# Will this change to a Trainium2 kernel pass its check?

The kernel runs 3 model parts in a row (gptneo, difft, gpt2xl) on the 8 cores of one Trainium2 chip. It is written with Tile and Bass and kept as a source tree under src/, which a build step joins into one file. The check builds it, runs it in the instruction-level simulator with the race detector on, and compares the outputs with a reference. The source before the change passes.

## The change

~~~diff
--- /dev/null
+++ b/src/common/chunks.py
@@ -0,0 +1,24 @@
+PARTS = {2048: ((12, 0), (4, 1536)), 1536: ((12, 0),), 1600: ((16, 0),)}
+def pieces(width, chunks):
+    out, at = [], 0
+    for n, first in PARTS[width]:
+        lo, hi = max(at, chunks.start), min(at + n, chunks.stop)
+        if lo < hi:
+            out.append((lo, hi, at, n, first))
+        at += n
+    return out
+def columns(rows, width, chunks):
+    p = width // sum(n for n, _ in PARTS[width])
+    for lo, hi, at, n, first in pieces(width, chunks):
+        yield lo, hi, rows[:, first : first + n * p].rearrange("t (p c) -> t c p", c=n)[:, lo - at : hi - at, :]
+def chunk(rows, width, c):
+    return next(columns(rows, width, range(c, c + 1)))[2][:, 0, :]
+def matrix(dst, src, width):
+    p = width // sum(n for n, _ in PARTS[width])
+    return [
+        (dst[:, lo:hi, :], src[first : first + n * p, :].rearrange("(p c) n -> p c n", c=n)) for lo, hi, _, n, first in pieces(width, range(0, 99))
+    ]
+def vector(dst, src, width):
+    p = width // sum(n for n, _ in PARTS[width])
+    return [(dst[:, lo:hi], src[first : first + n * p].rearrange("(p c) -> p c", c=n)) for lo, hi, _, n, first in pieces(width, range(0, 99))]
+
--- a/src/common/consts.py
+++ b/src/common/consts.py
@@ -41,31 +41,39 @@
     dve.tensor_copy(out=m.cb[:], in_=m.cst[:]).then_inc(s.cst_v, 1)
     for eng in (k.pe, k.act, k.pool):
         eng.wait_ge(s.cst_v, 2)
-    columns(k, 0, m.vrow0[:], [J["g_a"], J["b_a"]], m.vc1[:, :32])
+    for v in ("g_a", "b_a"):
+        landed(dve, k, J[v])
+    dve.tensor_copy(out=m.vc1[:, :32], in_=m.vb1[:, :32]).then_inc(s.cst_v, 1)
     for eng in (k.act, dve):
         eng.wait_ge(s.cst_v, 3)
 def vectors(k, at, n, i):
-    m = k.m
-    x = lambda *names: [J["x_" + v] for v in names]
-    calls = (
-        None, (m.vrow1, [J[v] for v in ("b_o", "g_m", "b_m", "b_down", "b_up")], m.vc1[:, 32:]), (m.vrow2, [J["d_g_a"], J["d_g_m"]], m.vc2[:]),
-        (m.lamr, [J["lam"]], m.lamc[:]), (m.vrow3, x("g_a", "b_a", "b_o", "g_m", "b_m", "b_down"), m.vc3[:]),
-        (m.vrow4, x("b_q", "b_k", "b_v", "b_up"), m.vc4[:]), (m.vrow5, x("b_last"), m.vc5[:]),
-    )
-    columns(k, i, calls[i][0][:], *calls[i][1:])
+    m, dve = k.m, k.dve
+    if i == 0:
+        x = [J["x_" + v] for v in ("g_a", "b_a", "b_o", "g_m", "b_m", "b_down")]
+        for j in (*(J[f"{v}{h}"] for v in ("b_o", "g_m", "b_m", "b_down") for h in range(2)), J["d_g_a"], J["d_g_m"], *x):
+            landed(dve, k, j)
+        dve.tensor_copy(out=m.vc1[:, 32:96], in_=m.vb1[:, 32:])
+        dve.tensor_copy(out=m.vc2[:], in_=m.vb2[:])
+        dve.tensor_copy(out=m.vc3[:], in_=m.vb3[:])
+        return
+    rows, names, out = (
+        (m.vrow1, ("b_up",), m.vc1[:, 96:]), (m.lamr, ("lam",), m.lamc[:]), (m.vrow4, ("x_b_q", "x_b_k", "x_b_v", "x_b_up"), m.vc4[:]),
+        (m.vrow5, ("x_b_last",), m.vc5[:]),
+    )[i - 1]
+    columns(k, i, rows[:], [J[v] for v in names], out)
 def settle(k, at, n):
     landed(k.dve, k, J["x_core"])
     k.dve.tensor_copy(out=k.m.selown[:], in_=k.m.x_core[:, : k.m.selown.shape[1]]).then_inc(k.s.cst_v, 1)
     for eng in (k.pe, k.act, k.pool, k.dve):
-        eng.wait_ge(k.s.cst_v, 10)
+        eng.wait_ge(k.s.cst_v, 8)
 def columns(k, i, rows, loaded, out):
     n, width = rows.shape
     for j in loaded:
         landed(k.pe, k, j)
-    if i:
+    if i > 1:
         k.pe.wait_ge(k.s.cst_v, 2 + i)
     ps = k.bank[7][:].bitcast(BF16)[:width, :n]
     k.pe.transpose(ps, rows, k.m.identb[:n, :n]).then_inc(k.s.cst_pe, 1)
-    k.dve.wait_ge(k.s.cst_pe, i + 1)
+    k.dve.wait_ge(k.s.cst_pe, i)
     k.dve.tensor_copy(out=out, in_=ps).then_inc(k.s.cst_v, 1)
 
--- a/src/common/own.py
+++ b/src/common/own.py
@@ -1,3 +1,4 @@
+from src.common.chunks import chunk
 from src.common.ctx import ACT, ALU, AX
 PE, DVE, NORM = 2, 10, 3
 TABLE = "natural_log_exp_and_others"
@@ -8,7 +9,8 @@
     if q >= 2:
         k.dve.wait_ge(sent, 16 * (q // 2))
     return h, sent
-def fold(k, e, rx, parts, sel, p, chunks, a, alone=False):
+def fold(k, e, rx, parts, sel, width, chunks, a, alone=False):
+    p = width // chunks
     pe, s = k.pe, k.s
     pe.wait_ge(*rx)
     if e:
@@ -17,7 +19,7 @@
     out = k.bank[7][:p, : chunks * n * a].rearrange("p (c t) -> p c t", c=chunks)
     for t, rows in enumerate(parts):
         for c in range(chunks):
-            last = pe.matmul(out[:, c, t * a : t * a + a], rows[:, c * p : c * p + p], sel, start=True, stop=True)
+            last = pe.matmul(out[:, c, t * a : t * a + a], chunk(rows, width, c), sel, start=True, stop=True)
     last.then_inc(s.ex_pe, PE if alone else 1)
     return out
 def add(k, e, out, psum, res, alone=False):
--- a/src/common/rows.py
+++ b/src/common/rows.py
@@ -1,4 +1,5 @@
 from src.common import exchange
+from src.common.chunks import columns
 from src.common.ctx import ACT, BF16, G
 def evacuate(k, n, out, width, after=()):
     b = n % G
@@ -32,7 +33,10 @@
             eng.wait_ge(*pair)
         eng.wait_ge(s.gfull[b], n // G + 1)
         copy = eng.tensor_copy if n % 2 else eng.copy
-        copy(out=out[:tok, c0 * p : (c0 + here) * p], in_=bank[:tok, : here * p]).then_inc(s.gfree[b], 1)
+        src = bank[:tok, : here * p].rearrange("t (c p) -> t c p", p=p)
+        for lo, hi, dst in columns(out[:tok, :], chunks * p, range(c0, c0 + here)):
+            last = copy(out=dst, in_=src[:, lo - c0 : hi - c0, :])
+        last.then_inc(s.gfree[b], 1)
         n += 1
     return n
 def publish(k, at, n, i, yT, e, dst):
--- a/src/difft/exchange.py
+++ b/src/difft/exchange.py
@@ -29,7 +29,7 @@
     m, s = k.m, k.s
     e, tok = E[f"p{g}"], tokens(g)
     x = m.res[:, :C, tok]
-    ps = own.fold(k, e, (getattr(s, f"a2a_p{g}"), exchange.SENDERS), recv(k, g), m.sel16, 128, C, A)
+    ps = own.fold(k, e, (getattr(s, f"a2a_p{g}"), exchange.SENDERS), recv(k, g), m.sel16, D, C, A)
     own.add(k, e, x, ps, m.y0T[:, :C, tok])
     own.sums(k, e, Q[f"p{g}"], x, 128, C, mean=False)
 def attn_norm(k, at, n, g, load):
@@ -38,6 +38,6 @@
     m, s = k.m, k.s
     e = E[f"e{g}"]
     t0, t1 = GROUPS[g][0] * A, (GROUPS[g][-1] + 1) * A
-    ps = own.fold(k, e, (getattr(s, f"a2a_e{g}"), exchange.SENDERS), recv(k, g), m.sel16, 128, C, A, alone=True)
+    ps = own.fold(k, e, (getattr(s, f"a2a_e{g}"), exchange.SENDERS), recv(k, g), m.sel16, D, C, A, alone=True)
     own.add(k, e, m.y1T[:, :, t0:t1], ps, m.res[:, :C, tokens(g)], alone=True)
 
--- a/src/difft/plan.py
+++ b/src/difft/plan.py
@@ -36,19 +36,20 @@
     return getattr(k.m, f"{name}_{2 - i % 2 if i else 0}")
 def small(k):
     i, m = k.ins, k.m
-    row = lambda name, at: Load("d_" + name, m.vrow2[at : at + C, :], i["difft_" + name].rearrange("(c p) -> c p", p=128))
-    return [row("g_a", 0), row("g_m", C), Load("lam", m.lamr[:], i["difft_lam"][:, :])]
-def matrix(k, name, p=128):
-    return k.ins["difft_w_" + name].rearrange("(c p) n -> p c n", p=p)
+    col = lambda name, at: Load("d_" + name, m.vb2[:, at : at + C], i["difft_" + name].rearrange("(p c) -> p c", c=C))
+    return [col("g_a", 0), col("g_m", C), Load("lam", m.lamr[:], i["difft_lam"][:, :])]
+def matrix(k, name):
+    return k.ins["difft_w_" + name].rearrange("(p c) n -> p c n", c=C)
 def attention_loads(k, gate):
     i, m = k.ins, k.m
+    gate = [*gate, (k.s.ag_h2, 16)]
     turn = lambda name, j, half: Load(f"{name}{half}", m.csr[:, j, :, half, :], i["difft_" + name].rearrange("(t p) f -> p t f", p=128), gate)
     return [
         turn("cos", 0, 0), turn("cos", 0, 1), turn("sin", 1, 0), turn("sin", 1, 1), Load("g_h", m.ghr[:], i["difft_g_h"][:].partition_broadcast(128), gate),
-        *(Load("d_w" + n, getattr(m, "d_w" + n)[:], matrix(k, n), gate) for n in "qkv"), Load("d_wo", m.d_wo[:], matrix(k, "o", E), gate),
+        *(Load("d_w" + n, getattr(m, "d_w" + n)[:], matrix(k, n), gate) for n in "qkv"), Load("d_wo", m.d_wo[:], k.ins["difft_w_o"].rearrange("(c p) n -> p c n", p=E), gate),
     ]
 def gate_loads(k, gate):
     return [Load("d_gate", k.m.d_gate[:], matrix(k, "mgate"), gate), Load("d_up", k.m.d_up[:], matrix(k, "mup"), gate)]
 def down_load(k, gate):
-    return [Load("d_dn", k.m.d_dn[:], matrix(k, "mdown"), [*gate, (k.s.ag_i2, 16)])]
+    return [Load("d_dn", k.m.d_dn[:], k.ins["difft_w_mdown"].rearrange("(c p) n -> p c n", p=128), [*gate, (k.s.ag_i2, 16)])]
 
--- a/src/gpt2xl/enter.py
+++ b/src/gpt2xl/enter.py
@@ -1,4 +1,5 @@
 from src.common import exchange, own, rows
+from src.common.chunks import chunk
 from src.common.ctx import ACT, ALU, G
 from src.gpt2xl.config import A, B, B_A, B_O, C, D, G_A, P
 from src.order import E
@@ -38,12 +39,12 @@
         pe.wait_ge(s.gfree[b], (n + half) // G)
         for j in range(8):
             c = half * 8 + j
-            last = pe.matmul(k.bank[b][:P, j * B : j * B + B], m.x3n[:, c * P : c * P + P], m.selx, start=True, stop=True)
+            last = pe.matmul(k.bank[b][:P, j * B : j * B + B], chunk(m.x3n[:], D, c), m.selx, start=True, stop=True)
         last.then_inc(s.gfull[b], 1)
     b = (n + 2) % G
     pe.wait_ge(s.gfree[b], (n + 2) // G)
     for c in range(C):
-        last = pe.matmul(k.bank[b][:P, c * A : c * A + A], m.x3[:, c * P : c * P + P], m.selown[:], start=True, stop=True)
+        last = pe.matmul(k.bank[b][:P, c * A : c * A + A], chunk(m.x3[:], D, c), m.selown[:], start=True, stop=True)
     last.then_inc(s.gfull[b], 1)
     cols = lambda first, n, w: m.vc3[:, first : first + n].unsqueeze(2).to_broadcast([P, n, w])
     for half in range(2):
--- a/src/gpt2xl/exchange.py
+++ b/src/gpt2xl/exchange.py
@@ -5,7 +5,7 @@
 def attn_out(k, at, n):
     m, s = k.m, k.s
     e, q, x = E["x0"], Q["x0"], m.x_own[:]
-    ps = own.fold(k, e, (s.a2a_x0, exchange.SENDERS), [m.x_recv[:]], m.sel6, P, C, A)
+    ps = own.fold(k, e, (s.a2a_x0, exchange.SENDERS), [m.x_recv[:]], m.sel6, D, C, A)
     own.add(k, e, x, ps, x)
     own.sums(k, e, q, x, P, C, mean=True)
     own.rstd(k, e, q, A, P, D, True, False)
@@ -18,7 +18,7 @@
 def fold_out(k, at, n):
     m, s = k.m, k.s
     e = E["x1"]
-    ps = own.fold(k, e, (s.a2a_x1, exchange.SENDERS), [m.x_recv[:]], m.sel6, P, C, A, alone=True)
+    ps = own.fold(k, e, (s.a2a_x1, exchange.SENDERS), [m.x_recv[:]], m.sel6, D, C, A, alone=True)
     k.dve.wait_ge(s.f_r, 1)
     own.add(k, e, m.y2T[:], ps, m.x_own[:], alone=True)
 
--- a/src/gpt2xl/plan.py
+++ b/src/gpt2xl/plan.py
@@ -37,7 +37,7 @@
     own = lambda v: vec(v)[bass.ds(k.pid * STEP, COLS)].rearrange("(c p) -> c p", p=128)
     return [
         Load("x_core", m.x_core[:], k.nc.inline_tensor(core_table(), name="core_table")[bass.ds(k.pid * 128, 128), :]),
-        *(Load("x_" + v, m.vrow3[j * C : j * C + C, :], vec(v).rearrange("(c p) -> c p", p=P)) for j, v in enumerate(("g_a", "b_a", "b_o", "g_m", "b_m", "b_down"))),
+        *(Load("x_" + v, m.vb3[:, j * C : j * C + C], vec(v).rearrange("(p c) -> p c", c=C)) for j, v in enumerate(("g_a", "b_a", "b_o", "g_m", "b_m", "b_down"))),
         *(Load("x_" + v, m.vrow4[2 * j : 2 * j + 2, :], own(v)) for j, v in enumerate(("b_q", "b_k", "b_v"))),
         Load("x_b_up", m.vrow4[6:VECS4, :], vec("b_up")[: HID - LAST].rearrange("(c p) -> c p", p=128)),
         Load("x_b_last", m.vrow5[:], vec("b_up")[HID - LAST :].rearrange("(c p) -> c p", c=1)),
@@ -48,7 +48,7 @@
 def tall(name, dst, src, gate):
     return [Load(name, dst[:96], src[:96], gate), Load(name + "_4", dst[96:], src[96:], gate)]
 def rows(k, name):
-    return k.ins["gpt2xl_w_" + name].rearrange("(c p) n -> p c n", p=P)
+    return k.ins["gpt2xl_w_" + name].rearrange("(p c) n -> p c n", c=C)
 def qkv_loads(k, gate):
     return [ld for n in "qkv" for ld in tall("x_w" + n, getattr(k.m, "x_w" + n)[:], rows(k, n)[:, :, bass.ds(k.pid * STEP, COLS)], gate)]
 def out_load(k, gate):
--- a/src/gptneo/exchange.py
+++ b/src/gptneo/exchange.py
@@ -16,7 +16,7 @@
     if e == 0:
         k.pe.wait_ge(s.res, 2)
         k.dve.wait_ge(s.res, 2)
-    ps = own.fold(k, e, (getattr(s, f"a2a_o{g}"), exchange.SENDERS), [m.recv[:, t, :] for t in GROUPS[g]], m.sel16, 128, C, A)
+    ps = own.fold(k, e, (getattr(s, f"a2a_o{g}"), exchange.SENDERS), [m.recv[:, t, :] for t in GROUPS[g]], m.sel16, D, C, A)
     own.add(k, e, x, ps, x)
     own.sums(k, e, q, x, 128, C, mean=True)
 def attn_norm(k, at, n, g, load):
--- a/src/gptneo/norm_in.py
+++ b/src/gptneo/norm_in.py
@@ -1,6 +1,6 @@
 from src.common.ctx import ACT, ALU, BF16, G
 from src.common.stream import landed
-from src.gptneo.config import B_A, G_A
+from src.gptneo.config import B_A, C, G_A
 from src.loads import J
 def stats(k, at, n, t):
     m, s, act, dve = k.m, k.s, k.act, k.dve
@@ -36,7 +36,7 @@
     bank = k.bank[b][:].bitcast(BF16)
     for j in range(8):
         c = half * 8 + j
-        last = pe.transpose(bank[:, j * 128 : j * 128 + 128], m.xn[:, c * 128 : c * 128 + 128], m.identb[:])
+        last = pe.transpose(bank[:, j * 128 : j * 128 + 128], m.xn[:].rearrange("t (p c) -> t c p", c=C)[:, c, :], m.identb[:])
     last.then_inc(s.gfull[b], 1)
     eng = k.dve if half else k.act
     eng.wait_ge(s.gfull[b], n // G + 1)
--- a/src/gptneo/out.py
+++ b/src/gptneo/out.py
@@ -1,12 +1,12 @@
 from src.common import exchange, own
-from src.gptneo.config import A, C, GROUPS
+from src.gptneo.config import A, C, D, GROUPS
 from src.gptneo.exchange import tokens
 from src.order import E
 def fold(k, g):
     m, s = k.m, k.s
     e = E[f"d{g}"]
     tok = tokens(g)
-    ps = own.fold(k, e, (getattr(s, f"a2a_d{g}"), exchange.SENDERS), [m.recv[:, t, :] for t in GROUPS[g]], m.sel16, 128, C, A)
+    ps = own.fold(k, e, (getattr(s, f"a2a_d{g}"), exchange.SENDERS), [m.recv[:, t, :] for t in GROUPS[g]], m.sel16, D, C, A)
     k.dve.wait_ge(s.res, 3 + g)
     own.add(k, e, m.y0T[:, :, tok], ps, m.res[:, :, tok])
 
--- a/src/gptneo/own_in.py
+++ b/src/gptneo/own_in.py
@@ -1,6 +1,7 @@
+from src.common.chunks import chunk
 from src.common.ctx import ALU, BF16
 from src.common.stream import landed
-from src.gptneo.config import A, B_O, C, T
+from src.gptneo.config import A, B_O, D, T
 from src.loads import J
 def load(k, at, n, half):
     m, s, pe, dve = k.m, k.s, k.pe, k.dve
@@ -12,7 +13,7 @@
     ps = k.bank[7][:].bitcast(BF16)[:, : 8 * T * A].rearrange("p (c t) -> p c t", c=8)
     for j in range(8):
         c = half * 8 + j
-        last = pe.transpose(ps[:, j, :], m.xrow[: T * A, c * 128 : c * 128 + 128], m.identb[: T * A, : T * A])
+        last = pe.transpose(ps[:, j, :], chunk(m.xrow[: T * A, :], D, c), m.identb[: T * A, : T * A])
     last.then_inc(s.res_pe, 1)
     dve.wait_ge(s.res_pe, half + 1)
     bias = m.vc1[:, B_O + half * 8 : B_O + half * 8 + 8].unsqueeze(2).to_broadcast([128, 8, T * A])
--- a/src/gptneo/plan.py
+++ b/src/gptneo/plan.py
@@ -1,9 +1,9 @@
 from concourse import bass
-from src.common import arena
+from src.common import arena, chunks
 from src.common.ctx import BF16, F32
 from src.common.stream import Load
-from src.gptneo.config import A, C, D, E, H, M, T, VECS
-VECTORS = ("g_a", "b_a", "b_o", "g_m", "b_m", "b_down", "b_up")
+from src.gptneo.config import A, C, D, E, H, M, T
+VECTORS = ("b_o", "g_m", "b_m", "b_down")
 def front(k, at):
     return arena.row(
         k, at,
@@ -20,20 +20,25 @@
     return arena.row(k, up, ("up", [128, C, M * 128], BF16)), arena.row(k, down, ("dn", [128, M, D], BF16))
 def loads(k, consts):
     i, m = k.ins, k.m
-    w = lambda name: i["gptneo_" + name].rearrange("(c p) n -> p c n", p=128)
-    x = i["gptneo_x"]
+    name = lambda v: i["gptneo_" + v]
+    x = name("x")
     xt = lambda t, gate=(): Load(f"x{t}", (m.xin0, m.xin1)[t % 2][:], x[t * 128 : t * 128 + 128, :], gate)
     read = lambda t: [(k.s.ln_v, 3 * t + 3)]
-    at = lambda j: m.vrow0[j * C : j * C + C, :] if j < 2 else m.vrow1[(j - 2) * C : min(j * C + C, VECS) - 2 * C, :]
-    vec = {v: Load(v, at(j), i["gptneo_" + v].rearrange("(c p) -> c p", p=128)) for j, v in enumerate(VECTORS)}
-    up = [Load(f"up{h}", m.up[:, 8 * h : 8 * h + 8, :], w("w_up")[:, 8 * h : 8 * h + 8, :]) for h in range(2)]
+    qkv = {v: Load(v, getattr(m, v)[:], name("w_" + v[1]).rearrange("(p c) n -> p c n", c=C)) for v in ("wq", "wk", "wv")}
     first = [
-        xt(0), *consts, vec["g_a"], vec["b_a"], Load("wq", m.wq[:], w("w_q")), xt(1), Load("wk", m.wk[:], w("w_k")), Load("wv", m.wv[:], w("w_v"))
+        xt(0), *consts, *(Load(v, m.vb1[:, j * C : j * C + C], name(v).rearrange("(p c) -> p c", c=C)) for j, v in enumerate(("g_a", "b_a"))),
+        qkv["wq"], xt(1), qkv["wk"], qkv["wv"],
     ]
+    vectors = [
+        Load(f"{v}{h}", dst, src) for j, v in enumerate(VECTORS, 2) for h, (dst, src) in enumerate(chunks.vector(m.vb1[:, j * C : j * C + C], name(v), D))
+    ]
+    up = [Load(f"up{h}", dst, src) for h, (dst, src) in enumerate(chunks.matrix(m.up[:], name("w_up"), D))]
+    down = name("w_down").rearrange("(c p) n -> p c n", p=128)
     rest = lambda small: [
         *(Load(f"own{t}", m.xrow[t * A : t * A + A, :], x[bass.ds(k.pid * A + t * 128, A), :]) for t in range(T)),
-        *(vec[v] for v in VECTORS[2:]), xt(2, read(0)), Load("wo", m.wo[:], w("w_o")), *small, xt(3, read(1)), *up, xt(4, read(2)),
-        *(Load(f"dn{h}", m.dn[:, 4 * h : 4 * h + 4, :], w("w_down")[:, 4 * h : 4 * h + 4, :], [(k.s.a2a_o0, 16)]) for h in range(2)),
+        xt(2, read(0)), Load("wo", m.wo[:], name("w_o").rearrange("(c p) n -> p c n", p=128)), *vectors,
+        Load("b_up", m.vrow1[:], name("b_up").rearrange("(c p) -> c p", p=128)), *small, xt(3, read(1)), *up, xt(4, read(2)),
+        *(Load(f"dn{h}", m.dn[:, 4 * h : 4 * h + 4, :], down[:, 4 * h : 4 * h + 4, :], [(k.s.a2a_o0, 16)]) for h in range(2)),
     ]
     return first, rest
 
--- a/src/layout.py
+++ b/src/layout.py
@@ -24,11 +24,10 @@
         ("res", [128, neo.C, neo.T * neo.A], F32), ("y0T", [128, neo.C, neo.T * neo.A], BF16),
     )
     recv = arena.row(k, part, ("part0", [128, 2, 2048], BF16), ("part1", [128, 2, 2048], BF16))
-    arena.row(k, part, ("cst", [128, consts.COLS], F32), ("vrow0", [32, 128], BF16))
+    arena.row(k, part, ("cst", [128, consts.COLS], F32), ("vb1", [128, neo.B_UP], BF16))
     arena.row(
         k, recv + 16384,
-        ("vrow1", [neo.VECS - 32, 128], BF16), ("vrow2", [dif.VECS, 128], BF16), ("lamr", [4, dif.E], BF16),
-        ("vrow3", [xl.VECS, xl.P], BF16), ("vrow4", [xl.VECS4, 128], BF16), ("vrow5", [1, xl.LAST], BF16),
+        ("vrow1", [neo.M, 128], BF16), ("vb2", [128, dif.VECS], BF16), ("lamr", [4, dif.E], BF16), ("vb3", [xl.P, xl.VECS], BF16), ("vrow4", [xl.VECS4, 128], BF16), ("vrow5", [1, xl.LAST], BF16),
     )
     gather = arena.row(k, recv, ("recv", [128, 5, 2048], BF16))
     arena.row(k, recv + 1024, ("d_recv", [128, 5, dif.D], BF16))
--- a/src/loads.py
+++ b/src/loads.py
@@ -1,6 +1,6 @@
 ORDER = (
-    "x0", "cst", "g_a", "b_a", "wq", "x1", "wk", "wv", "own0", "own1", "own2", "own3", "own4", "b_o", "g_m", "b_m", "b_down", "b_up",
-    "x2", "wo",
+    "x0", "cst", "g_a", "b_a", "wq", "x1", "wk", "wv", "own0", "own1", "own2", "own3", "own4", "x2", "wo",
+    "b_o0", "b_o1", "g_m0", "g_m1", "b_m0", "b_m1", "b_down0", "b_down1", "b_up",
     "d_g_a", "d_g_m", "lam", "x_core", "x_g_a", "x_b_a", "x_b_o", "x_g_m", "x_b_m", "x_b_down", "x_b_q", "x_b_k", "x_b_v", "x_b_up", "x_b_last",
     "x3", "up0", "up1", "x4", "dn0", "dn1",
     "cos0", "cos1", "sin0", "sin1", "g_h", "d_wq", "d_wk", "d_wv", "d_wo", "x_wq", "x_wq_4", "x_wk", "x_wk_4", "x_wv", "x_wv_4",
--- a/src/schedule.py
+++ b/src/schedule.py
@@ -52,8 +52,8 @@
             (attn.weights, t - 1), (qkv.values, t), (attn.mix, t - 1), (norm_in.turn, t + 1, 1), (oproj.tile, t - 1),
         ]
         if t == 2:
-            for i in range(1, 7):
-                steps.insert(2 * i, (consts.vectors, i))
+            for i in range(5):
+                steps.insert(2 * i + 2, (consts.vectors, i))
             steps.append((consts.settle,))
         if t == 3:
             steps.insert(3, (own_in.load, 0))
@@ -70,9 +70,9 @@
 def feed(k, at, n):
     up, down = (lambda g, j: (ffn.up, g, j)), (lambda g, u: (ffn.down, g, u))
     n = go(
-        k, at, n, (attn.scores, 4), (dprep.cut,), up(0, 0), (attn.weights, 4), up(0, 1), (exchange.attn_fold, 1), (attn.mix, 4), up(0, 2),
-        (exchange.attn_norm, 1, True), (oproj.tile, 4), (load, dplan.attention_loads, ("o", 4)), (load, xplan.qkv_loads, ("o", 4)), up(0, 3),
-        up(1, 0), up(1, 1), (exchange.attn_fold, 2), up(1, 2), (exchange.attn_norm, 2, True), up(1, 3), *(up(2, j) for j in range(4)),
+        k, at, n, (attn.scores, 4), (dprep.cut,), up(0, 0), (attn.weights, 4), (attn.mix, 4), (exchange.attn_fold, 1), (oproj.tile, 4),
+        (load, lambda k, end: dplan.attention_loads(k, end) + xplan.qkv_loads(k, end), ("o", 4)), (exchange.attn_norm, 1, True), up(0, 1), up(0, 2),
+        (exchange.attn_fold, 2), up(0, 3), (exchange.attn_norm, 2, True), *(up(1, j) for j in range(4)), *(up(2, j) for j in range(4)),
         (load, dplan.gate_loads, ("up", 2)),
     )
     return go(
@@ -91,11 +91,11 @@
         (dqkv.turn, 2, q), (dattn.weights, 2), (dqkv.values, 2), (dattn.out, 1), (doproj.tile, 1), (dattn.turn, 2), (dqkv.turn, 2, kk),
         (dattn.mix, 2), (dattn.scores, 3), (rows.publish, 0, k.m.y0T[:], E["d2"], k.y0s[:, :, :]), (dattn.weights, 3), (dattn.out, 2), (doproj.tile, 2),
         (dattn.turn, 3), up(0, 0), (own.fetch,), (dattn.mix, 3), up(0, 1), (dattn.out, 3), (doproj.tile, 3), (load, xplan.key_load, ("do", 3)),
-        up(0, 2), up(0, 3), *(down(0, u) for u in range(3)),
+        (dex.attn_fold, 1), up(0, 2), (dex.attn_norm, 1, True), up(0, 3), *(down(0, u) for u in range(3)),
     )
     n = go(
-        k, at, n, (dex.attn_fold, 1), (dex.attn_norm, 1, True), (dex.attn_fold, 2), (dex.attn_norm, 2, False), (dex.fold_out, 0), (xenter.send,),
-        up(1, 0), up(1, 1), (xenter.norm, True), up(1, 2), (xenter.pick,), up(1, 3), (xqkv.project,), (load, xplan.value_load, ("xq",)),
+        k, at, n, (dex.attn_fold, 2), (dex.attn_norm, 2, True), up(1, 0), (dex.fold_out, 0), (xenter.send,), up(1, 1), up(1, 2), (xenter.norm, True),
+        up(1, 3), (xenter.pick,), (xqkv.project,), (load, xplan.value_load, ("xq",)),
     )
     keys = lambda first: [(xkeys.turn, u) for u in range(first, first + 4)]
     return go(
~~~

## Review

The diff moves several vector tiles in src/layout.py: vb1 takes the place of vrow0 beside cst, and vb2 and vb3 lie among the tiles placed at recv + 16384. This read of src/layout.py asks where these tiles start and which tiles share their bytes.

~~~text
$ cat -n src/layout.py | sed -n '1,75p'
1	from src.common import arena, consts, sems
2	from src.common.ctx import BF16, F32
3	from src.difft import config as dif
4	from src.difft import plan as dplan
5	from src.gpt2xl import config as xl
6	from src.gpt2xl import plan as xplan
7	from src.gptneo import config as neo
8	from src.gptneo import plan as nplan
9	def take(k):
10	    sems.take(k)
11	    place(k)
12	    arena.banks(k)
13	    consts.views(k)
14	def place(k):
15	    k.base = (k.nc.sbuf_usable_end - k.nc.sbuf_bytes_remaining + 31) // 32 * 32
16	    part = arena.row(
17	        k, 0,
18	        ("cb", [128, consts.COLS], BF16), ("ident", [128, 128], F32), ("hsel", [128, 2], F32), ("ones", [128, 128], F32), ("eps", [128, 1], F32),
19	        ("vc1", [128, neo.VECS], F32), ("vc2", [128, dif.VECS], F32), ("vc3", [xl.P, xl.VECS], F32), ("vc4", [128, xl.VECS4], F32), ("vc5", [xl.LAST, 1], F32),
20	        ("lamc", [dif.E, 4], F32), ("lamp", [dif.E, 2], F32), ("lame", [128, 2], F32), ("cutv", [128, 2], F32),
21	        ("x_core", [128, 8], F32), ("selown", [128, xl.A], BF16), ("x3", [128, xl.D], BF16),
22	        ("ex_sq", [128, 512], F32), ("ex_ta", [128, 512], F32), ("ex_st", [128, 64], F32), ("ex_mm", [128, 64], F32),
23	        ("ex_var", [128, 32], F32), ("ex_ln", [128, 32], F32), ("ex_rs", [128, 32], F32), ("hown0", [128, 512], BF16), ("hown1", [128, 512], BF16),
24	        ("res", [128, neo.C, neo.T * neo.A], F32), ("y0T", [128, neo.C, neo.T * neo.A], BF16),
25	    )
26	    recv = arena.row(k, part, ("part0", [128, 2, 2048], BF16), ("part1", [128, 2, 2048], BF16))
27	    arena.row(k, part, ("cst", [128, consts.COLS], F32), ("vrow0", [32, 128], BF16))
28	    arena.row(
29	        k, recv + 16384,
30	        ("vrow1", [neo.VECS - 32, 128], BF16), ("vrow2", [dif.VECS, 128], BF16), ("lamr", [4, dif.E], BF16),
31	        ("vrow3", [xl.VECS, xl.P], BF16), ("vrow4", [xl.VECS4, 128], BF16), ("vrow5", [1, xl.LAST], BF16),
32	    )
33	    gather = arena.row(k, recv, ("recv", [128, 5, 2048], BF16))
34	    arena.row(k, recv + 1024, ("d_recv", [128, 5, dif.D], BF16))
35	    arena.row(k, recv + 16384, ("x_recv", [xl.B, xl.D], BF16))
36	    front = arena.row(
37	        k, gather, ("hT0", [128, 8, 16, 32], BF16), ("hT1", [128, 8, 16, 32], BF16), ("hT2", [128, 8, 16, 16], BF16), ("hid0", [128, 8, 2, 128], BF16)
38	    )
39	    arena.row(k, gather + 12288, ("xrow", [80, 2048], BF16))
40	    arena.row(k, gather + 4096, ("d_h0", [128, 8, 12, 16], BF16))
41	    arena.row(k, gather + 8192, ("d_h1", [128, 8, 12, 32], BF16))
42	    arena.row(k, gather + 16384, ("d_h2", [128, 8, 12, 16], BF16))
43	    arena.row(k, front - 4096, ("d_hid", [128, 4, 2, 128], BF16))
44	    up = nplan.front(k, front)
45	    qkv = dplan.attention(k, front)
46	    out = qkv + 24576
47	    down, end = nplan.ffn(k, up, up + 32768, out)
48	    dplan.extra(k, out + 6144)
49	    ends = [dplan.gates(k, up) - down, dplan.work(k, down) - end, xplan.matrices(k, front, qkv, out) - up, xplan.work(k, down + 12800) - end]
50	    print("layout", end, k.nc.sbuf_usable_end - k.base - end, ends)
51	    assert max(ends) <= 0
~~~

The lines showed vb1 would follow cst from offset part on, the bytes of part0 and part1, while vrow1 lay at recv + 16384 before. The old vectors at recv + 16384 share bytes with recv and x_recv. This read follows the oproj.tile step in the diff's schedule hunk: which part tile does oproj write for each token tile, and at which columns?

~~~text
$ cat -n src/gptneo/oproj.py | sed -n '1,60p'
1	from src.common import exchange, rows
2	from src.common.ctx import G
3	from src.common.stream import landed
4	from src.gptneo.config import GROUP_OF, GROUPS, H
5	from src.gptneo.exchange import send
6	from src.loads import J
7	from src.order import E
8	def tile(k, at, n, t):
9	    m, s, pe = k.m, k.s, k.pe
10	    g, nmix = GROUP_OF[t], at["mix", t]
11	    part = exchange.buffer(k, E[f"o{g}"])[0][:, t - GROUPS[g][0], :]
12	    after = exchange.free(k, E[f"o{g}"])
13	    mix = (m.mix0, m.mix1)[t % 2]
14	    pe.wait_ge(s.gfree[nmix % G], nmix // G + 1)
15	    if t == 0:
16	        landed(pe, k, J["wo"])
17	    for cb in range(4):
18	        b = (n + cb) % G
19	        pe.wait_ge(s.gfree[b], (n + cb) // G)
20	        for hh in range(H):
21	            last = pe.matmul(k.bank[b][:], mix[:, hh, :], m.wo[:, hh, cb * 512 : cb * 512 + 512], start=hh == 0, stop=hh == H - 1)
22	        last.then_inc(s.gfull[b], 1)
23	        rows.evacuate(k, n + cb, part[:, cb * 512 : cb * 512 + 512], 512, after)
24	    at["o", t] = n + 3
25	    if t == GROUPS[g][-1]:
26	        send(k, g, E[f"o{g}"], n + 3, getattr(s, f"a2a_o{g}"))
27	    return n + 4
~~~

The layout hunk places vb1 behind cst, from offset part on, where part0 starts too. The diff's schedule hunk moves the vectors steps and reorders feed. This read of src/schedule.py asks at which iterations norm_in, own_in, oproj.tile, the vectors steps and settle stand, and what runs between them.

~~~text
$ cat -n src/schedule.py | sed -n '22,100p'
22	def run(k):
23	    layout.take(k)
24	    with sections.section(k):
25	        at = {}
26	        n = front(k, at)
27	        n = feed(k, at, n)
28	        n = difft(k, at, n)
29	        gpt2xl(k, at, n)
30	        sections.finish(k)
31	    sections.store(k)
32	def go(k, at, n, *steps):
33	    for step, *args in steps:
34	        after = step(k, at, n, *args)
35	        n = n if after is None else after
36	    return n
37	def load(k, at, n, make, *slots):
38	    stream.issue(k, J, make(k, *([(k.s.gfull[at[j] % G], at[j] // G + 1)] for j in slots)))
39	def front(k, at):
40	    first, rest = plan.loads(k, consts.loads(k))
41	    stream.issue(k, J, first)
42	    k.pid = k.sp.partition_id()
43	    stream.issue(k, J, rest(dplan.small(k) + xplan.small(k)))
44	    k.act.preload_act_table_set(own.TABLE)
45	    consts.fill(k)
46	    n = go(k, at, 0, (norm_in.stats, 0))
47	    consts.build(k)
48	    n = go(k, at, n, (norm_in.scale, 0), (norm_in.turn, 0, 0), (norm_in.turn, 0, 1))
49	    for t in range(neo.T):
50	        steps = [
51	            (norm_in.stats, t + 1), (qkv.queries, t), (attn.scores, t - 1), (norm_in.scale, t + 1), (qkv.keys, t), (norm_in.turn, t + 1, 0),
52	            (attn.weights, t - 1), (qkv.values, t), (attn.mix, t - 1), (norm_in.turn, t + 1, 1), (oproj.tile, t - 1),
53	        ]
54	        if t == 2:
55	            for i in range(1, 7):
56	                steps.insert(2 * i, (consts.vectors, i))
57	            steps.append((consts.settle,))
58	        if t == 3:
59	            steps.insert(3, (own_in.load, 0))
60	            steps.insert(8, (own_in.load, 1))
61	        steps = [s for s in steps if len(s) == 1 or s[0] is consts.vectors or 0 <= s[1] < neo.T]
62	        if t == 3:
63	            steps.insert(10, (exchange.attn_fold, 0))
64	        if t == 4:
65	            steps = [
66	                (qkv.queries, 4), (exchange.attn_norm, 0, False), (qkv.keys, 4), (attn.scores, 3), (qkv.values, 4), (attn.weights, 3), (attn.mix, 3), (oproj.tile, 3)
67	            ]
68	        n = go(k, at, n, *steps)
69	    return n
70	def feed(k, at, n):
71	    up, down = (lambda g, j: (ffn.up, g, j)), (lambda g, u: (ffn.down, g, u))
72	    n = go(
73	        k, at, n, (attn.scores, 4), (dprep.cut,), up(0, 0), (attn.weights, 4), up(0, 1), (exchange.attn_fold, 1), (attn.mix, 4), up(0, 2),
74	        (exchange.attn_norm, 1, True), (oproj.tile, 4), (load, dplan.attention_loads, ("o", 4)), (load, xplan.qkv_loads, ("o", 4)), up(0, 3),
75	        up(1, 0), up(1, 1), (exchange.attn_fold, 2), up(1, 2), (exchange.attn_norm, 2, True), up(1, 3), *(up(2, j) for j in range(4)),
76	        (load, dplan.gate_loads, ("up", 2)),
77	    )
78	    return go(
79	        k, at, n, down(0, 0), down(0, 1), (dprep.tables,), *(down(0, u) for u in range(2, 8)), *(down(1, u) for u in range(4)), (dex.enter_fold, 0),
80	        down(1, 4), down(1, 5), (dex.enter_norm, 0, True), down(1, 6), down(1, 7), *(down(2, u) for u in range(4)), (load, dplan.down_load, ("dn", 2)),
81	    )
82	def difft(k, at, n):
83	    q, kk = 0, 1
84	    up, down = (lambda g, c: (dffn.up, g, c)), (lambda g, u: (dffn.down, g, u))
85	    n = go(
86	        k, at, n, (own.fetch,), (dqkv.heads, 0, q), (dqkv.heads, 0, kk), (dqkv.turn, 0, q), (dqkv.values, 0), (dqkv.turn, 0, kk), (dex.enter_fold, 1),
87	        (dattn.scores, 0), (dex.enter_norm, 1, False), (dattn.weights, 0), (dattn.turn, 0), (dex.enter_fold, 2), (dattn.mix, 0),
88	        (dex.enter_norm, 2, False), (dattn.out, 0), (doproj.tile, 0), (load, xplan.out_load, ("do", 0)),
89	        (dqkv.heads, 1, q), (dqkv.heads, 1, kk), (dqkv.turn, 1, q), (dqkv.values, 1), (dex.attn_fold, 0), (dqkv.turn, 1, kk), (dattn.scores, 1),
90	        (dex.attn_norm, 0, False), (dqkv.heads, 2, q), (dattn.weights, 1), (dattn.turn, 1), (dattn.scores, 2), (dqkv.heads, 2, kk), (dattn.mix, 1),
91	        (dqkv.turn, 2, q), (dattn.weights, 2), (dqkv.values, 2), (dattn.out, 1), (doproj.tile, 1), (dattn.turn, 2), (dqkv.turn, 2, kk),
92	        (dattn.mix, 2), (dattn.scores, 3), (rows.publish, 0, k.m.y0T[:], E["d2"], k.y0s[:, :, :]), (dattn.weights, 3), (dattn.out, 2), (doproj.tile, 2),
93	        (dattn.turn, 3), up(0, 0), (own.fetch,), (dattn.mix, 3), up(0, 1), (dattn.out, 3), (doproj.tile, 3), (load, xplan.key_load, ("do", 3)),
94	        up(0, 2), up(0, 3), *(down(0, u) for u in range(3)),
95	    )
96	    n = go(
97	        k, at, n, (dex.attn_fold, 1), (dex.attn_norm, 1, True), (dex.attn_fold, 2), (dex.attn_norm, 2, False), (dex.fold_out, 0), (xenter.send,),
98	        up(1, 0), up(1, 1), (xenter.norm, True), up(1, 2), (xenter.pick,), up(1, 3), (xqkv.project,), (load, xplan.value_load, ("xq",)),
99	    )
100	    keys = lambda first: [(xkeys.turn, u) for u in range(first, first + 4)]
~~~

Oproj line 11 picks slot t minus GROUPS[g][0] of the exchange buffer, line 23 has it written, and the one load awaited is wo, at line 16 for t=0; schedule lines 49 to 57 put oproj.tile 0 last at t=1 and the vectors steps at t=2. The hazards are vb1 overwritten or raced by oproj tile 0 or 1, the cst_v counts, the attention loads and part reuse. How wide is COLS, hence where is vb1?

~~~text
$ cat -n src/common/consts.py | sed -n '1,75p'
1	import numpy as np
2	from concourse import mybir
3	from src.common.ctx import ALU, BF16, EPS
4	from src.common.stream import Load, landed
5	from src.loads import J
6	NEG = -1e30
7	IDENT, MASK_D, MASK_F, SEL16, ROT, SELX, SEL6, SUM, HSEL, COLS = 0, 128, 256, 384, 400, 496, 544, 552, 808, 810
8	def table():
9	    t = np.zeros((128, COLS), np.float32)
10	    i, j = np.arange(128)[:, None], np.arange(128)[None, :]
11	    t[:, IDENT : IDENT + 128] = i == j
12	    t[:, MASK_D : MASK_D + 128] = np.where(j > i, NEG, 0)
13	    t[:, MASK_F : MASK_F + 128] = np.where(j <= i, NEG, 0)
14	    t[:, SEL16 : SEL16 + 16] = i % 16 == np.arange(16)[None, :]
15	    for f in range(48):
16	        t[48 + f, ROT + f], t[f, ROT + 48 + f] = -1, 1
17	        t[2 * f + 1, SELX + f] = 1
18	    t[:, SEL6 : SEL6 + 6] = i % 6 == np.arange(6)[None, :]
19	    for half in range(2):
20	        t[:, SUM + 128 * half : SUM + 128 * half + 128] = (i % 64 == j % 64) & (j // 64 == half)
21	        t[:, HSEL + half] = np.arange(128) // 64 == half
22	    return t
23	def loads(k):
24	    return [Load("cst", k.m.cst[:], k.nc.inline_tensor(table(), name="cst_table")[:, :])]
25	def views(k):
26	    m = k.m
27	    m.identb, m.maskd, m.maskf = (m.cb[:, c : c + 128] for c in (IDENT, MASK_D, MASK_F))
28	    m.sel16 = m.cb[:, SEL16 : SEL16 + 16]
29	    m.rot = m.cb[:96, ROT : ROT + 96]
30	    m.selx, m.sel6 = m.cb[:, SELX : SELX + 48], m.cb[:48, SEL6 : SEL6 + 6]
31	    m.sumsel = [m.cb[:, SUM + 128 * half : SUM + 128 * half + 128] for half in range(2)]
32	def fill(k):
33	    k.dve.memset(k.m.ones[:], 1.0)
34	    k.dve.memset(k.m.eps[:], EPS).then_inc(k.s.cst_v, 1)
35	    k.act.wait_ge(k.s.cst_v, 1)
36	def build(k):
37	    m, s, dve = k.m, k.s, k.dve
38	    landed(dve, k, J["cst"])
39	    dve.tensor_copy(out=m.ident[:], in_=m.cst[:, IDENT : IDENT + 128])
40	    dve.tensor_copy(out=m.hsel[:], in_=m.cst[:, HSEL : HSEL + 2])
41	    dve.tensor_copy(out=m.cb[:], in_=m.cst[:]).then_inc(s.cst_v, 1)
42	    for eng in (k.pe, k.act, k.pool):
43	        eng.wait_ge(s.cst_v, 2)
44	    columns(k, 0, m.vrow0[:], [J["g_a"], J["b_a"]], m.vc1[:, :32])
45	    for eng in (k.act, dve):
46	        eng.wait_ge(s.cst_v, 3)
47	def vectors(k, at, n, i):
48	    m = k.m
49	    x = lambda *names: [J["x_" + v] for v in names]
50	    calls = (
51	        None, (m.vrow1, [J[v] for v in ("b_o", "g_m", "b_m", "b_down", "b_up")], m.vc1[:, 32:]), (m.vrow2, [J["d_g_a"], J["d_g_m"]], m.vc2[:]),
52	        (m.lamr, [J["lam"]], m.lamc[:]), (m.vrow3, x("g_a", "b_a", "b_o", "g_m", "b_m", "b_down"), m.vc3[:]),
53	        (m.vrow4, x("b_q", "b_k", "b_v", "b_up"), m.vc4[:]), (m.vrow5, x("b_last"), m.vc5[:]),
54	    )
55	    columns(k, i, calls[i][0][:], *calls[i][1:])
56	def settle(k, at, n):
57	    landed(k.dve, k, J["x_core"])
58	    k.dve.tensor_copy(out=k.m.selown[:], in_=k.m.x_core[:, : k.m.selown.shape[1]]).then_inc(k.s.cst_v, 1)
59	    for eng in (k.pe, k.act, k.pool, k.dve):
60	        eng.wait_ge(k.s.cst_v, 10)
61	def columns(k, i, rows, loaded, out):
62	    n, width = rows.shape
63	    for j in loaded:
64	        landed(k.pe, k, j)
65	    if i:
66	        k.pe.wait_ge(k.s.cst_v, 2 + i)
67	    ps = k.bank[7][:].bitcast(BF16)[:width, :n]
68	    k.pe.transpose(ps, rows, k.m.identb[:n, :n]).then_inc(k.s.cst_pe, 1)
69	    k.dve.wait_ge(k.s.cst_pe, i + 1)
70	    k.dve.tensor_copy(out=out, in_=ps).then_inc(k.s.cst_v, 1)
~~~

COLS is 810 F32, so cst ends at 810 x 4 = 3240 bytes and vb1 (likely aligned upward) lies below byte 4096, slot 0 of part0; cb=3 starts at 1536 x 2 = 3072. Following oproj lines 11 and 12 to src/common/exchange.py: does buffer give part0 for E["o0"], and does free add a wait?

~~~text
$ cat -n src/common/exchange.py | sed -n '1,60p'
1	SENDERS, READ = 16, 16
2	def buffer(k, x):
3	    return ((k.m.part0, k.s.tx0), (k.m.part1, k.s.tx1))[x % 2]
4	def free(k, x):
5	    return [(buffer(k, x)[1], READ * (x // 2))] if x >= 2 else []
6	def scatter_rows(k, src, dst, rx, read, a):
7	    free = "t d" if len(src.shape) == 3 else "d"
8	    k.pool.remote_dma_broadcast_einops(dst, src, rx, read, rearrange=f"R (S a) {free} -> S (R a) {free}", sizes={"a": a, "S": 8})
9	def gather(k, src, dst, rx, read):
10	    k.pool.remote_dma_broadcast_einops(dst, src, rx, read, repeat="R p f -> S p R f")
11	def gather_rows(k, src, dst, rx, read):
12	    k.pool.remote_dma_broadcast_einops(dst, src, rx, read, repeat="R p f -> S R p f")
~~~

Line 3 selects part0 for even exchange numbers and line 5 adds no wait for numbers below 2. Whether E["o0"] is even was not shown. This search over src asks how E numbers o0, what GROUPS and B_UP are, which lines name cst_v or cst_pe, and where arena.row is defined.

~~~text
$ grep -rnE '^(E|GROUPS|GROUP_OF|ORDER|SLOTS|SLOT)\b|"o0"|B_UP\b|cst_v|cst_pe|def row\(|def landed|def issue|part0|part1|^Q\b|exchanges' src
src/gptneo/config.py:7:GROUPS = ((0, 1), (2, 3), (4,))
src/gptneo/config.py:8:GROUP_OF = (0, 0, 1, 1, 2)
src/gptneo/config.py:13:G_A, B_A, B_O, G_M, B_M, B_DOWN, B_UP, VECS = 0, 16, 32, 48, 64, 80, 96, 104
src/gptneo/ffn.py:4:from src.gptneo.config import A, B_UP, C, GROUPS, M
src/gptneo/ffn.py:35:            func=ACT.Gelu_apprx_tanh, bias=m.vc1[:, B_UP + c : B_UP + c + 1],
src/common/arena.py:10:def row(k, offset, *specs):
src/common/stream.py:5:def issue(k, order, loads):
src/common/stream.py:13:def landed(eng, k, j):
src/common/consts.py:34:    k.dve.memset(k.m.eps[:], EPS).then_inc(k.s.cst_v, 1)
src/common/consts.py:35:    k.act.wait_ge(k.s.cst_v, 1)
src/common/consts.py:41:    dve.tensor_copy(out=m.cb[:], in_=m.cst[:]).then_inc(s.cst_v, 1)
src/common/consts.py:43:        eng.wait_ge(s.cst_v, 2)
src/common/consts.py:46:        eng.wait_ge(s.cst_v, 3)
src/common/consts.py:58:    k.dve.tensor_copy(out=k.m.selown[:], in_=k.m.x_core[:, : k.m.selown.shape[1]]).then_inc(k.s.cst_v, 1)
src/common/consts.py:60:        eng.wait_ge(k.s.cst_v, 10)
src/common/consts.py:66:        k.pe.wait_ge(k.s.cst_v, 2 + i)
src/common/consts.py:68:    k.pe.transpose(ps, rows, k.m.identb[:n, :n]).then_inc(k.s.cst_pe, 1)
src/common/consts.py:69:    k.dve.wait_ge(k.s.cst_pe, i + 1)
src/common/consts.py:70:    k.dve.tensor_copy(out=out, in_=ps).then_inc(k.s.cst_v, 1)
src/common/exchange.py:3:    return ((k.m.part0, k.s.tx0), (k.m.part1, k.s.tx1))[x % 2]
src/common/sems.py:4:    "cst_pe", "cst_v",
src/order.py:1:ROWS = ("o0", "o1", "o2", "d0", "d1", "d2", "p0", "p1", "p2", "e0", "e1", "x0", "e2", "x1")
src/order.py:2:E = {name: i for i, name in enumerate(ROWS)}
src/order.py:3:Q = {name: i for i, name in enumerate(r for r in ROWS if r[0] != "e" and r != "x1")}
src/difft/config.py:7:GROUPS = ((0,), (1, 2), (3,))
src/difft/config.py:8:GROUP_OF = (0, 1, 1, 2)
src/layout.py:26:    recv = arena.row(k, part, ("part0", [128, 2, 2048], BF16), ("part1", [128, 2, 2048], BF16))
src/loads.py:1:ORDER = (
src/gpt2xl/config.py:13:B_QKV, B_UP, VECS4 = 0, 6, 12
src/gpt2xl/blocks.py:4:from src.gpt2xl.config import A, B, B_UP, BLOCK, C, D, HP, LAST, M
src/gpt2xl/blocks.py:43:        in1=m.vc4[:, B_UP : B_UP + full].unsqueeze(2).to_broadcast([128, full, B]), op=ALU.add,
src/gpt2xl/keys.py:5:SLOTS = B * 2 // 8
~~~

src/order.py lines 1 and 2 give o0 number 0, so part0; GROUPS puts tile 0 in slot 0; B_UP is 96, so vb1 holds 96 x 2 = 192 bytes a partition. The diff's layout hunk leads to src/common/arena.py: are tiles placed end to end at the offset, and with what alignment?

~~~text
$ cat -n src/common/arena.py | sed -n '1,50p'
1	from src.common.ctx import F32
2	def place(k, name, shape, dtype, offset):
3	    size = 4 if dtype == F32 else 2
4	    for n in shape[1:]:
5	        size *= n
6	    t = k.nc.alloc_sbuf_tensor_at(name, list(shape), dtype, offset=k.base + offset)
7	    setattr(k.m, name, t)
8	    k.placed.append(t)
9	    return offset + (size + 31) // 32 * 32
10	def row(k, offset, *specs):
11	    for name, shape, dtype in specs:
12	        offset = place(k, name, shape, dtype, offset)
13	    return offset
14	def banks(k):
15	    k.bank = [k.nc.alloc_psum_tensor(f"bank{b}", [128, 512], F32) for b in range(8)]
16	def everything(k):
17	    return [t[:] for t in (*k.placed, *k.bank)]
~~~

Arena line 9 rounds to 32 and lines 10 to 13 place tiles end to end: cst 3240 becomes 3264, so vb1 spans bytes 3264 to 3456 from part, inside slot 0's first 4096. Oproj line 23 calls rows.evacuate: which engine writes columns 1536 to 2048 of tile 0, and after which waits?

~~~text
$ cat -n src/common/rows.py | sed -n '1,50p'
1	from src.common import exchange
2	from src.common.ctx import ACT, BF16, G
3	def evacuate(k, n, out, width, after=()):
4	    b = n % G
5	    eng = k.dve if n % 2 else k.act
6	    for sem, value in after:
7	        eng.wait_ge(sem, value)
8	    eng.wait_ge(k.s.gfull[b], n // G + 1)
9	    src = k.bank[b][: out.shape[0], :width]
10	    if n % 2:
11	        ins = eng.tensor_copy(out=out, in_=src)
12	    else:
13	        ins = eng.activation(out=out, in_=src, func=ACT.Copy)
14	    ins.then_inc(k.s.gfree[b], 1)
15	def complete(eng, k, n):
16	    for j in (n - 1, n):
17	        eng.wait_ge(k.s.gfree[j % G], j // G + 1)
18	def turn(k, n, yT, ready, out, after=()):
19	    pe, s = k.pe, k.s
20	    p, chunks, tok = yT.shape
21	    pe.wait_ge(*ready)
22	    for c0 in range(0, chunks, 8):
23	        b = n % G
24	        pe.wait_ge(s.gfree[b], n // G)
25	        bank = k.bank[b][:].bitcast(BF16)
26	        here = min(8, chunks - c0)
27	        for j in range(here):
28	            last = pe.transpose(bank[:tok, j * p : j * p + p], yT[:, c0 + j, :], k.m.identb[:p, :p])
29	        last.then_inc(s.gfull[b], 1)
30	        eng = k.dve if n % 2 else k.act
31	        for pair in after:
32	            eng.wait_ge(*pair)
33	        eng.wait_ge(s.gfull[b], n // G + 1)
34	        copy = eng.tensor_copy if n % 2 else eng.copy
35	        copy(out=out[:tok, c0 * p : (c0 + here) * p], in_=bank[:tok, : here * p]).then_inc(s.gfree[b], 1)
36	        n += 1
37	    return n
38	def publish(k, at, n, i, yT, e, dst):
39	    p, chunks, tok = yT.shape
40	    n = turn(k, n, yT, (k.s.ex_v, 10 * (e + 1)), k.m.yrow[:], [(k.s.txy, exchange.READ * i)] if i else [])
41	    complete(k.pool, k, n - 1)
42	    exchange.gather_rows(k, k.m.yrow[:tok, : chunks * p], dst, getattr(k.s, f"rx_y{i}"), k.s.txy)
43	    return n
44	def arrived(k, at, n, i):
45	    k.pool.wait_ge(getattr(k.s, f"rx_y{i}"), exchange.SENDERS)
46	    k.pool.nop().then_inc(getattr(k.s, f"y{i}"), 1)
~~~

Rows lines 4 to 14 write through DVE for odd n, ACT for even n, and wait for gfull and, with an empty after, nothing else; the parity of tile 0's n is not shown. The landed and issue lines found in src/common/stream.py decide the rest: which queues carry loads, and does landing of wo imply that b_o0 to b_down1 landed?

~~~text
$ cat -n src/common/stream.py | sed -n '1,40p'
1	RING = 12
2	class Load:
3	    def __init__(self, name, dst, src, gate=()):
4	        self.name, self.dst, self.src, self.gate = name, dst, src, gate
5	def issue(k, order, loads):
6	    for ld in loads:
7	        j = order[ld.name]
8	        if j >= RING:
9	            k.sp.wait_ge(k.s.ld[j % RING], 16 * (j // RING))
10	        for sem, value in ld.gate:
11	            k.sp.wait_ge(sem, value)
12	        k.sp.dma_start(out=ld.dst, in_=ld.src).then_inc(k.s.ld[j % RING], 16)
13	def landed(eng, k, j):
14	    eng.wait_ge(k.s.ld[j % RING], 16 * (j // RING + 1))
~~~

Stream lines 7 to 14 issue every load on k.sp and count per ring slot of 12: in the new order wo is 14 and b_o0 to b_down1 are 15 to 22, so wo's wait covers none of them. The open question is which verdict the check gives: does the library's race detector compare addresses across tensors, or flag the read?

~~~text
$ grep -rnE '[Rr]ace.?(detect|cond|check)|detect_race|happens.before|vector.clock|uninitiali[sz]ed|stale read' lib/concourse
(library or docs, not printed)
~~~

The search pointed to lib/concourse/race_detector.pyi, and to lib/concourse/timeline_sim.py near lines 176 to 197, which name the uninitialised-read check and the race detector; it did not show whether addresses are compared across tensors. This read of the detector's stub asks what it compares and when it reports a race.

~~~text
$ cat -n lib/concourse/race_detector.pyi | sed -n '1,60p'
(library or docs, not printed)
~~~

The stub imports PhysicalAccessPattern and AccessFootprint and defines ClockKey, which likely means comparison by address; the lines read do not state when two writes to SBUF are reported as a race. One matter still bears on ordering: does any engine wait for b_o0 to b_down1, or a later load, before oproj.tile 0 at t=1? This search asks for the uses of landed and of the ld semaphores in src.

~~~text
$ grep -rnE 'landed\(|\.ld\[|ld_' src
src/gptneo/own_in.py:9:            landed(pe, k, J[f"own{t}"])
src/gptneo/norm_in.py:8:    landed(dve, k, J[f"x{t}"])
src/gptneo/ffn.py:20:        landed(pe, k, J["up0"])
src/gptneo/ffn.py:21:        landed(pe, k, J["up1"])
src/gptneo/ffn.py:49:            landed(pe, k, J["dn0"])
src/gptneo/ffn.py:50:            landed(pe, k, J["dn1"])
src/gptneo/qkv.py:9:        landed(pe, k, J[("wq", "wk")[part]])
src/gptneo/qkv.py:43:        landed(pe, k, J["wv"])
src/gptneo/oproj.py:16:        landed(pe, k, J["wo"])
src/schedule.py:97:        k, at, n, (dex.attn_fold, 1), (dex.attn_norm, 1, True), (dex.attn_fold, 2), (dex.attn_norm, 2, False), (dex.fold_out, 0), (xenter.send,),
src/schedule.py:104:        (rows.arrived, 0), (dex.fold_out, 1), down(2, 0), (xex.attn_out,), down(2, 1), down(2, 2),
src/schedule.py:108:        k, at, n, (xblocks.up,), (dex.fold_out, 2), (rows.publish, 1, k.m.y1T[:], E["e2"], k.y1s[:, :, :]), (xblocks.down,), (rows.arrived, 1),
src/schedule.py:109:        (xex.fold_out,), (rows.publish, 2, k.m.y2T[:], E["x1"], k.y2s[:, :, :]), (rows.arrived, 2),
src/common/stream.py:9:            k.sp.wait_ge(k.s.ld[j % RING], 16 * (j // RING))
src/common/stream.py:12:        k.sp.dma_start(out=ld.dst, in_=ld.src).then_inc(k.s.ld[j % RING], 16)
src/common/stream.py:13:def landed(eng, k, j):
src/common/stream.py:14:    eng.wait_ge(k.s.ld[j % RING], 16 * (j // RING + 1))
src/common/consts.py:38:    landed(dve, k, J["cst"])
src/common/consts.py:57:    landed(k.dve, k, J["x_core"])
src/common/consts.py:64:        landed(k.pe, k, j)
src/difft/ffn.py:18:            landed(pe, k, J["d_gate"])
src/difft/ffn.py:19:            landed(pe, k, J["d_up"])
src/difft/ffn.py:49:            landed(pe, k, J["d_dn"])
src/difft/exchange.py:37:def fold_out(k, at, n, g):
src/difft/qkv.py:17:        landed(pe, k, J[("d_wq", "d_wk")[part]])
src/difft/qkv.py:48:        landed(pe, k, J["d_wv"])
src/difft/prep.py:24:        landed(pe, k, J[name])
src/difft/prep.py:33:    landed(dve, k, J["g_h"])
src/difft/oproj.py:17:        landed(pe, k, J["d_wo"])
src/build.py:39:            todo += ast.iter_child_nodes(n)
src/build.py:135:            for x in ast.iter_child_nodes(n):
src/build.py:142:            for x in ast.iter_child_nodes(n):
src/gpt2xl/attn.py:86:    landed(pe, k, J["x_v"])
src/gpt2xl/exchange.py:18:def fold_out(k, at, n):
src/gpt2xl/qkv.py:12:        landed(pe, k, J["x_w" + "qkv"[part]])
src/gpt2xl/qkv.py:13:        landed(pe, k, J["x_w" + "qkv"[part] + "_4"])
src/gpt2xl/blocks.py:23:    landed(k.pe, k, J["x_wo"])
src/gpt2xl/blocks.py:30:    landed(pe, k, J["x_up"])
src/gpt2xl/blocks.py:31:    landed(pe, k, J["x_up_4"])
src/gpt2xl/blocks.py:56:        landed(k.pe, k, J[name])
(41 lines in all)
~~~

The list, 40 of 41 lines, showed no wait of PE, ACT or DVE for b_o0 to b_down1 before oproj.tile 0 (SP's ring wait at stream line 9 holds back later loads): norm_in waits for x loads, qkv for wq, wk and wv, oproj for wo. Thus vb1's columns 32 to 95 and part0's slot 0 share bytes with unordered writes. Not read: attn, norm_in's full file, a2a and ag_h2 waits, and the detector's Rust source. What does the check report?

## Verdict

1. The change puts vectors b_o, g_m, b_m and b_down into vb1[:, 32:], placed after cst at part. Before, vrow1 held them at recv + 16384, and only g_a and b_a (vrow0) lay behind cst.
2. Addresses: cst is 810 x 4 = 3240 bytes, rounded to 3264 (arena line 9). vb1 is 96 x 2 = 192 bytes, so it spans 3264 to 3456 from part; columns 32 on start at 3264 + 64 = 3328. part0 starts at part, and slot 0 is 2048 x 2 = 4096 bytes.
3. E["o0"] is 0, so oproj.tile 0 writes part0 slot 0 at t=1; cb=3 covers bytes 3072 to 4096, over vb1. exchange.free adds no wait below 2.
4. The new ORDER makes wo 14 and b_o0 to b_down1 15 to 22. oproj line 16 waits for wo only. stream lines 7 to 14 issue later loads without a tie to that wait; the listed landed uses show no wait for them before vectors 0.
5. vectors 0 reads vb1 on DVE at t=2, after tile 0's evacuation. The DMA writes and the evacuation are unordered, and the copy could take overwritten columns.
6. cst_v closes: three, four columns calls, settle make 8; cst_pe starts at 1.
7. Still open: the ag_h2 gate on k.sp, and the feed and difft reorder. The vb1 overlap weighs most: a data race.

Forecast: data race.

## The check

~~~text
tile_stack_gptneo_difft_gpt2xl.py: 41 modules, 1760 lines
E   concourse.bass_interp.WorkerRaceCondition: Worker process crashed during simulation: 1 (exit code 1), 2 (exit code 1), 3 (exit code 1), 4 (exit code 1), 5 (exit code 1), 6 (exit code 1), 7 (exit code 1), 8 (exit code 1)
E   Worker 1 raised bass_rust.RaceCondition: Single-core race (core 0)
E   WRITE(timed_kernel/part0_122) without proper synchronization with prior op WRITE(timed_kernel/vb1_125) that updates ld3 to 32, but this WRITE only waited on ld3 >= 16. The prior op is SDMA packets on HWDGE queue of SP (qSPDynamicHW) engines 0,1,2,3,4,5,6,7,8,9,10,11,12,13,14,15 (#15 on engine 0).
E   Prior Instruction I-280 :  SP DMACopy wait:S[ld3]>=16 out=[dt.bfloat16@timed_kernel/vb1_125_set+32:[[96, 128], [1, 12]]] in=[dt.bfloat16@gptneo_b_o_set:[[12, 128], [1, 12]]] queue=qSPDynamicHW mode=Copy oob_is_err=True cce_op=AluOpType.bypass single_packet=False ant_dge_precooked=True  update:S[ld3]+=16 layer=timed_kernel
E   Current Instruction I-755 : ACT Activation wait:S[gfull2]>=4 out=[dt.bfloat16@timed_kernel/part0_122_set+1536:[[4096, 128], [1, 512]]] in=[dt.float32@bank2_set:[[512, 128], [1, 512]], 0, 1, 0] func=ActivationFunctionType.Copy  update:S[gfree2]++1 layer=timed_kernel
E   Prior WRITE AP: PhysicalAccessPattern(ap=[[96, 128], [1, 12]], offset=32, dtype=dt.bfloat16, dynamic_ap_info=None, memref='timed_kernel/vb1_125', memsetref='timed_kernel/vb1_125_set', shape_register=None, bass_ap=None)
E   Current WRITE AP: PhysicalAccessPattern(ap=[[4096, 128], [1, 512]], offset=1536, dtype=dt.bfloat16, dynamic_ap_info=None, memref='timed_kernel/part0_122', memsetref='timed_kernel/part0_122_set', shape_register=None, bass_ap=None)
E   Shadow view of prior WRITE:248
E   Shadow view of current WRITE:324
E   Prior Instruction Traceback:
E     File "test_sim_stack_gptneo_difft_gpt2xl.py", line 1161, in test_tile_stack_gptneo_difft_gpt2xl
E       _rtest()
E     File "test_sim_stack_gptneo_difft_gpt2xl.py", line 867, in test_tile_stack_gptneo_difft_gpt2xl
E       _ret = tile_stack_gptneo_difft_gpt2xl_kernel(tc, ins, outs)
E     File "src/main.py:9, in tile_stack_gptneo_difft_gpt2xl_kernel
E       schedule__run(common_ctx__Ctx(tc, ins, outs))
E     File "src/schedule.py:26, in schedule__run
E       n = schedule__front(k, at)
E     File "src/schedule.py:43, in schedule__front
E       common_stream__issue(k, loads__J, rest(difft_plan__small(k) + gpt2xl_plan__small(k)))
E     File "src/common/stream.py:12, in common_stream__issue
E       k.sp.dma_start(out=ld.dst, in_=ld.src).then_inc(k.s.ld[j % common_stream__RING], 16)
E   Current Instruction Traceback:
E     File "test_sim_stack_gptneo_difft_gpt2xl.py", line 1161, in test_tile_stack_gptneo_difft_gpt2xl
E       _rtest()
E     File "test_sim_stack_gptneo_difft_gpt2xl.py", line 867, in test_tile_stack_gptneo_difft_gpt2xl
E       _ret = tile_stack_gptneo_difft_gpt2xl_kernel(tc, ins, outs)
E     File "src/main.py:9, in tile_stack_gptneo_difft_gpt2xl_kernel
E       schedule__run(common_ctx__Ctx(tc, ins, outs))
E     File "src/schedule.py:26, in schedule__run
E       n = schedule__front(k, at)
E     File "src/schedule.py:68, in schedule__front
E       n = schedule__go(k, at, n, *steps)
E     File "src/schedule.py:34, in schedule__go
E       after = step(k, at, n, *args)
E     File "src/gptneo/oproj.py:23, in gptneo_oproj__tile
E       common_rows__evacuate(k, n + cb, part[:, cb * 512 : cb * 512 + 512], 512, after)
E     File "src/common/rows.py:14, in common_rows__evacuate
E       ins = eng.activation(out=out, in_=src, func=common_ctx__ACT.Copy)
E   caused by RuntimeError: in instruction I-755: OpDebugInfo(OpDebugInfoData { op_name: None, tensorizer_id: None, filename: Some("tile_stack_gptneo_difft_gpt2xl.py"), lineno: Some(600), bass_funcname: Some("common_rows__evacuate"), kernel_name: Some("test_tile_stack_gptneo_difft_gpt2xl:timed_kernel"), 
E   (The other workers' errors are in this exception's `raised`, and on stderr.)
1 failed
~~~

## Finding the cause

The output showed the write of part0 by ACT (I-755) unordered with the DMA of b_o into vb1 (I-280), as forecast by the byte overlap. It printed worker 1 alone. This search of check.log asks whether the other workers report a race too.

~~~text
$ grep -rnE 'without proper synchronization|Race|potentially conflicting' check.log
34:bass_rust.RaceCondition: Single-core race (core 7)
98:bass_rust.RaceCondition: Single-core race (core 0)
162:bass_rust.RaceCondition: Single-core race (core 5)
226:bass_rust.RaceCondition: Single-core race (core 1)
290:bass_rust.RaceCondition: Single-core race (core 3)
354:bass_rust.RaceCondition: Single-core race (core 2)
418:bass_rust.RaceCondition: Single-core race (core 6)
482:bass_rust.RaceCondition: Single-core race (core 4)
542:E   concourse.bass_interp.WorkerRaceCondition: Worker process crashed during simulation: 1 (exit code 1), 2 (exit code 1), 3 (exit code 1), 4 (exit code 1), 5 (exit code 1), 6 (exit code 1), 7 (exit code 1), 8 (exit code 1)
543:E   Worker 1 raised bass_rust.RaceCondition: Single-core race (core 0)
544:E   WRITE(timed_kernel/part0_122) without proper synchronization with prior op WRITE(timed_kernel/vb1_125) that updates ld3 to 32, but this WRITE only waited on ld3 >= 16. The prior op is SDMA packets on HWDGE queue of SP (qSPDynamicHW) engines 0,1,2,3,4,5,6,7,8,9,10,11,12,13,14,15 (#15 on engine 0).
~~~

The overlap of vb1 with part0 slot 0 is the cause, and earlier output showed part1 named in src/layout.py and src/common/exchange.py. Moving vb1 to part1's bytes depends on who writes there first and on settle. This search asks which lines in src touch vb1, call exchange.buffer, or use the wait in settle.

~~~text
$ grep -rnE 'vb1|exchange\.buffer|part[01]|[^a-z]buffer\(|consts\.settle|wait_ge\(k\.s\.cst_v' src
src/gptneo/plan.py:29:        xt(0), *consts, *(Load(v, m.vb1[:, j * C : j * C + C], name(v).rearrange("(p c) -> p c", c=C)) for j, v in enumerate(("g_a", "b_a"))),
src/gptneo/plan.py:33:        Load(f"{v}{h}", dst, src) for j, v in enumerate(VECTORS, 2) for h, (dst, src) in enumerate(chunks.vector(m.vb1[:, j * C : j * C + C], name(v), D))
src/gptneo/ffn.py:44:    part, after = exchange.buffer(k, E[f"d{g}"])[0], exchange.free(k, E[f"d{g}"])
src/gptneo/exchange.py:9:    src, read = exchange.buffer(k, x)
src/gptneo/exchange.py:28:    h, sent = own.buffer(k, q)
src/gptneo/oproj.py:11:    part = exchange.buffer(k, E[f"o{g}"])[0][:, t - GROUPS[g][0], :]
src/schedule.py:57:            steps.append((consts.settle,))
src/common/consts.py:35:    k.act.wait_ge(k.s.cst_v, 1)
src/common/consts.py:46:    dve.tensor_copy(out=m.vc1[:, :32], in_=m.vb1[:, :32]).then_inc(s.cst_v, 1)
src/common/consts.py:55:        dve.tensor_copy(out=m.vc1[:, 32:96], in_=m.vb1[:, 32:])
src/common/consts.py:68:        eng.wait_ge(k.s.cst_v, 8)
src/common/consts.py:74:        k.pe.wait_ge(k.s.cst_v, 2 + i)
src/common/own.py:7:def buffer(k, q):
src/common/exchange.py:2:def buffer(k, x):
src/common/exchange.py:3:    return ((k.m.part0, k.s.tx0), (k.m.part1, k.s.tx1))[x % 2]
src/common/exchange.py:5:    return [(buffer(k, x)[1], READ * (x // 2))] if x >= 2 else []
src/difft/ffn.py:44:    part, after = exchange.buffer(k, E[f"e{g}"])[0], exchange.free(k, E[f"e{g}"])
src/difft/exchange.py:13:    src, read = exchange.buffer(k, x)
src/difft/exchange.py:19:    h, sent = own.buffer(k, q)
src/difft/oproj.py:12:    part = exchange.buffer(k, E[f"p{g}"])[0][:, i - GROUPS[g][0], :]
src/layout.py:26:    recv = arena.row(k, part, ("part0", [128, 2, 2048], BF16), ("part1", [128, 2, 2048], BF16))
src/layout.py:27:    arena.row(k, part, ("cst", [128, consts.COLS], F32), ("vb1", [128, neo.B_UP], BF16))
src/gpt2xl/exchange.py:12:    h, sent = own.buffer(k, q)
src/gpt2xl/blocks.py:9:    part, after = exchange.buffer(k, x)[0][:B, 0, :D], exchange.free(k, x)
src/gpt2xl/blocks.py:19:    exchange.scatter_rows(k, part, k.m.x_recv[:], rx, exchange.buffer(k, x)[1], A)
~~~

All eight cores report a single-core race, and the lines show part1 reached through exchange.buffer for odd exchange numbers. The first odd one is o1, whose tile 2 runs at t=3, after settle at the end of t=2. Does placing vb1 at part + 8192 cure the race?

The message names I-755, an ACT Activation from oproj.tile through rows.evacuate writing part0 from column 1536 to 2047, unordered with I-280, the SP DMA of b_o into vb1 from column 32. The layout hunk put vb1 behind cst at part: bytes 3264 to 3456, inside part0 slot 0. E["o0"] is 0, so tile 0 writes that slot at t=1 after waiting for wo (load 14). b_o0 is load 15, in ring slot 3; its arrival raises ld3 to 32, for which the DVE copy in consts.vectors 0 waits at t=2. Before the change, vrow0 held g_a and b_a there, read in consts.build, and b_o lay at recv + 16384 in vrow1. Line 27 of src/layout.py set the race off.

~~~diff
--- a/src/layout.py
+++ b/src/layout.py
@@ -24,7 +24,8 @@
         ("res", [128, neo.C, neo.T * neo.A], F32), ("y0T", [128, neo.C, neo.T * neo.A], BF16),
     )
     recv = arena.row(k, part, ("part0", [128, 2, 2048], BF16), ("part1", [128, 2, 2048], BF16))
-    arena.row(k, part, ("cst", [128, consts.COLS], F32), ("vb1", [128, neo.B_UP], BF16))
+    arena.row(k, part, ("cst", [128, consts.COLS], F32))
+    arena.row(k, part + 8192, ("vb1", [128, neo.B_UP], BF16))
     arena.row(
         k, recv + 16384,
         ("vrow1", [neo.M, 128], BF16), ("vb2", [128, dif.VECS], BF16), ("lamr", [4, dif.E], BF16), ("vb3", [xl.P, xl.VECS], BF16), ("vrow4", [xl.VECS4, 128], BF16), ("vrow5", [1, xl.LAST], BF16),
~~~

The kernel likely passes. part1 starts 2 x 2048 x 2 = 8192 bytes after part, and its first writer is oproj.tile 2 at t=3; ACT and DVE wait there behind settle's cst_v 8, which follows the DVE reads of vb1. The ag_h2 gate on SP and the reordered steps remain unproved.

~~~text
tile_stack_gptneo_difft_gpt2xl.py: 41 modules, 1761 lines
Relative error of output 0 in the simulator: 4.185e-03
Relative error of output 1 in the simulator: 6.020e-03
Relative error of output 2 in the simulator: 7.256e-03
1 passed
~~~

## Why

In src/layout.py the change put vb1 behind cst, at bytes 3264 to 3456 from part, inside slot 0 of part0. At t=1 oproj.tile 0 writes that slot; the load awaited there is wo. The copy out of vb1 that waits for b_o0 (ld3 at 32) stands in consts.vectors 0 at t=2. The failing run named this pair: ACT's write of part0 and the SP queue's write of vb1. With vb1 alone moved to part + 8192, the start of part1, the check passed; the runs do not isolate which wait orders the accesses there.

In the source before the change and in the passing version, vectors lent bytes of part0 or part1 were awaited and read ahead of the first oproj write to those bytes; in the failing version oproj.tile 0's write stood ahead of the wait for b_o0.

Read before the verdict: src/layout.py:1-75, src/gptneo/oproj.py:1-60, src/schedule.py:22-100, src/common/consts.py:1-75, src/common/exchange.py:1-60, src/common/arena.py:1-50, src/common/rows.py:1-50, src/common/stream.py:1-40, lib/concourse/race_detector.pyi:1-60.
